# Will this change to a Trainium2 kernel pass its check?

The kernel runs 3 model parts in a row (granite350, mixerl, yuan) on the 8 cores of one Trainium2 chip. It is written with Tile and Bass and kept as a source tree under src/, which a build step joins into one file. The check builds it, runs it in the instruction-level simulator with the race detector on, and compares the outputs with a reference. The source before the change passes.

## The change

~~~diff
--- a/src/common/stream.py
+++ b/src/common/stream.py
@@ -6,25 +6,26 @@
         self.tc, self.nc, self.arena, self.n, self.batches = tc, tc.nc, arena, 0, 0
         self.sems = [tc.alloc_semaphore(f"ring{i}") for i in range(RINGS)]
         self.plan, self.tiles = [], {}
-    def add(self, name, shape, parts):
-        self.plan.append((name, shape, parts))
-    def batch(self, *items, behind=()):
+    def add(self, name, shape, parts, slot=None):
+        self.plan.append((name, shape, parts, len(self.plan) % SLOTS if slot is None else slot))
+    def batch(self, *items, behind=(), sent=()):
         self.batches += 1
         done = {}
         with self.tc.tile_critical(name=f"stream{self.batches}", done=done):
             if behind:
                 self.nc.sync.keepalive_nop([self.nc.sync.lower_ap(b[:]) for b in behind])
+                self.nc.sync.clobber_nop([self.nc.sync.lower_ap(b[:]) for b in sent])
             for item in items:
                 for eng, tile, sem, copies in self._upto(item) if isinstance(item, str) else [item]:
                     for out, src in copies:
                         eng.dma_start(out=out, in_=src).then_inc(sem, 16)
-                    done.setdefault((sem, 16 * len(copies)), []).extend([tile[:], *(b[:] for b in behind)])
-                    behind = ()
+                    done.setdefault((sem, 16 * len(copies)), []).extend([tile[:], *(b[:] for b in (*behind, *sent))])
+                    behind = sent = ()
     def _upto(self, last):
         name = None
         while name != last:
-            name, shape, parts = self.plan[self.n]
-            tile = self.tiles[name] = self.arena.place(name, shape, BF, SLOT * (self.n % SLOTS))
+            name, shape, parts, slot = self.plan[self.n]
+            tile = self.tiles[name] = self.arena.place(name, shape, BF, SLOT * slot)
             yield self.nc.sync, tile, self.sems[self.n % RINGS], [(part(tile), src) for src, part in parts]
             self.n += 1
 
--- a/src/granite350/mlp.py
+++ b/src/granite350/mlp.py
@@ -68,12 +68,13 @@
         pairs = [(m.hidT[:, 2 * b + f, i, :], w[:, i, 512 * n : 512 * n + 512]) for i in range(4)]
         mark = accumulate(S, nc, k.arena.bank(4 + 2 * b + n), pairs, first=f == 0, last=f == 1)
     return mark
-def down(S, nc, k):
+def down(S, nc, k, fill):
     m, ar = k.g, k.arena
     S.pe.wait(S.act, k.silu_done[3])
     own = _down(S, nc, k, 0, 0)
     flip(S, nc, k, 2)
     flip(S, nc, k, 3)
+    fill()
     S.dve.wait(S.pe, own)
     S.dve.mark(nc.vector.scalar_tensor_tensor(m.x1[:, 0:512], ar.bank(4), C.RESIDUAL, m.x1[:, 0:512], op0=ALU.mult, op1=ALU.add))
     for n, line in enumerate((S.act, S.dve)):
--- a/src/schedule.py
+++ b/src/schedule.py
@@ -40,8 +40,10 @@
     k.ss1, k.r1, k.ss2, k.r2 = (k.g.small[:, i : i + 1] for i in range(4))
     k.stream = Stream(ar, tc)
     granite_plan.loads(k.stream, k.w)
+    yuan_plan.loads_in(k.stream, yw, range(0, 2))
     mixer_plan.loads(k.stream, mw)
-    yuan_plan.loads(k.stream, yw)
+    yuan_plan.loads_in(k.stream, yw, range(2, 8))
+    yuan_plan.loads_down(k.stream, yw)
     k.beats = Beats(tc)
     k.sems = {n: tc.alloc_semaphore(f"in_{n}") for n in ("x", "cos", "sin", "gains", "late", "rows", *k.rows)}
     return k
@@ -64,19 +66,18 @@
         ex.send(g.vall[:], g.v[:], repeat="R (j i) f -> S (R i) j f", sizes={"i": 16})
         with k.beats.section("granite_query") as S:
             query.first(S, nc, k)
-        k.stream.batch("w_q1", "w_o1", gains[1], rows, *own, "w_down1", behind=(g.kall, g.vall))
+        k.stream.batch("w_q1", "w_o1", gains[1], rows, *own, "y_in1", behind=(g.kall, g.vall), sent=(g.kr, g.v))
         with k.beats.section("granite_own") as S:
             attention.run(S, nc, k)
             mixout.run(S, nc, k)
             mlp.own(S, nc, k)
         ex.pair(g.xr[:], g.xo[:])
-        k.stream.batch("y_in3", behind=(g.xr,))
+        k.stream.batch("y_in3", behind=(g.xr,), sent=(g.xo,))
         with k.beats.section("granite_other") as S:
             mlp.carry(k)
             S.act.wait(S.dve, c.turn_rows(S, nc, k.arena.bank(3)))
-            yuan_fold.run(S, nc, k, (0, 1), S.pool, nc.gpsimd)
-            mlp.hidden(S, nc, k, 1, lambda: yuan_fold.run(S, nc, k, (2, 3), S.dve, nc.vector))
-            mlp.down(S, nc, k)
+            mlp.hidden(S, nc, k, 1, lambda: yuan_fold.run(S, nc, k, (0, 1)))
+            mlp.down(S, nc, k, lambda: yuan_fold.run(S, nc, k, (2, 3)))
         ex.pair(g.got[:], g.part[:])
         k.stream.batch("y_in7")
         with k.beats.section("granite_rest") as S:
@@ -91,19 +92,19 @@
         with k.beats.section("mixer_wait") as S:
             mixer_fold.run(S, nc, k)
             between(S, nc, k)
-        fold(k, 4, 5, "dve")
+        fold(k, 4, 5)
         with k.beats.section("mixer_tokens") as S:
             tokens.run(S, nc, k)
         ex.send(m.x2full[:].rearrange("p c j f -> p c (j f)"), m.x2b[:].rearrange("p j f -> p (j f)"), repeat="R p f -> S p R f")
-        fold(k, 5, 7, "dve")
+        fold(k, 5, 7)
         waiting(k, 6, 60)
-        k.stream.batch("y_down2", behind=(m.x2full,))
+        k.stream.batch("y_down2", behind=(m.x2full,), sent=(m.x2b,))
         with k.beats.section("mixer_channels") as S:
             channels.first(S, nc, k)
         ex.send(flat(m.got[0]), flat(m.part[0], True), rearrange="R p (S f) -> S p R f")
         with k.beats.section("mixer_second_up") as S:
             channels.second_up(S, nc, k)
-        fold(k, 7, 8, "dve")
+        fold(k, 7, 8)
         waiting(k, 6, 40)
         with k.beats.section("mixer_output0") as S:
             output.run(S, nc, k, 0)
@@ -139,9 +140,9 @@
 def waiting(k, bank, count):
     with k.beats.section(f"warm{k.beats.k}") as S:
         warm.beat(S, k.nc, k, bank, count)
-def fold(k, a, b, line):
+def fold(k, a, b):
     with k.beats.section(f"yuan_fold{a}") as S:
-        yuan_fold.run(S, k.nc, k, range(a, b), getattr(S, line), getattr(S, line).eng)
+        yuan_fold.run(S, k.nc, k, range(a, b))
 def flat(tile, whole=False):
     return tile[:].rearrange("p c j f -> p (c j f)" if whole else "p c j f -> p c (j f)")
 def store(nc, k, outs):
--- a/src/yuan/fold.py
+++ b/src/yuan/fold.py
@@ -1,19 +1,11 @@
 from src.common.types import ACT, ALU
-def run(S, nc, k, blocks, line, eng):
+def run(S, nc, k, blocks):
     for i in blocks:
         w = k.stream.tiles[f"y_in{i}"]
         second = w[:, 2:4, :].rearrange("p a n -> p (a n)")
         first = w[:, 0:2, :].rearrange("p a n -> p (a n)")
-        last = nc.scalar.activation(second, second, ACT.Copy, scale=k.g_y[:, 8 + i : 9 + i])
-        if line is S.pool:
-            last = nc.scalar.activation(first, first, ACT.Copy, scale=k.g_y[:, i : i + 1])
-        line.wait(S.act, S.act.mark(last))
-        if line is S.pool:
-            line.mark(eng.tensor_tensor(first, first, second, op=ALU.add))
-        else:
-            line.mark(eng.scalar_tensor_tensor(first, first, k.g_y[:, i : i + 1], second, op0=ALU.mult, op1=ALU.add))
+        S.dve.wait(S.act, S.act.mark(nc.scalar.activation(second, second, ACT.Copy, scale=k.g_y[:, 8 + i : 9 + i])))
+        S.dve.mark(nc.vector.scalar_tensor_tensor(first, first, k.g_y[:, i : i + 1], second, op0=ALU.mult, op1=ALU.add))
         S.leave(S.act, w, k.consts.cols)
-        S.leave(line, w)
-        if line is S.dve:
-            S.leave(line, k.consts.cols)
+        S.leave(S.dve, w, k.consts.cols)
 
--- a/src/yuan/plan.py
+++ b/src/yuan/plan.py
@@ -24,18 +24,19 @@
         y0=recv(36352, "y0all", [128, 8, 1024]),
         y2=[recv(4096 * i, f"y2all{i}", [128, 8, 256]) for i in range(2)],
     )
-def loads(stream, w):
-    for i in range(8):
+def loads_in(stream, w, blocks):
+    for i in blocks:
         parts = []
         for half in range(2):
             for q, name in enumerate(("w_gate", "w_up")):
                 row = C.HALF * half + 128 * i
                 parts.append((w[name][row : row + 128, :], lambda t, n=2 * half + q: t[:, n, :]))
         stream.add(f"y_in{i}", [128, 4, C.OWN], parts)
+def loads_down(stream, w):
     for i in range(3):
         parts = []
         for q in range(2):
             a, n = C.HID[2 * i + q]
             parts.append((w["w_down"][a : a + n, :], lambda t, q=q, n=n: t[0:n, q, :]))
-        stream.add(f"y_down{i}", [128, 2, C.DIM], parts)
+        stream.add(f"y_down{i}", [128, 2, C.DIM], parts, slot=0 if i == 2 else None)
 
~~~

## Review

The change moves stream slots, adds a clobber of sent tiles and shifts the fold onto the vector engine. This first look asks how the stream places tiles, which ring count it uses, and how the batch registers its completion.

~~~text
$ cat -n src/common/stream.py | sed -n '1,40p'
1	from src.common.arena import SLOT, SLOTS
2	from src.common.types import BF
3	RINGS = 16
4	class Stream:
5	    def __init__(self, arena, tc):
6	        self.tc, self.nc, self.arena, self.n, self.batches = tc, tc.nc, arena, 0, 0
7	        self.sems = [tc.alloc_semaphore(f"ring{i}") for i in range(RINGS)]
8	        self.plan, self.tiles = [], {}
9	    def add(self, name, shape, parts):
10	        self.plan.append((name, shape, parts))
11	    def batch(self, *items, behind=()):
12	        self.batches += 1
13	        done = {}
14	        with self.tc.tile_critical(name=f"stream{self.batches}", done=done):
15	            if behind:
16	                self.nc.sync.keepalive_nop([self.nc.sync.lower_ap(b[:]) for b in behind])
17	            for item in items:
18	                for eng, tile, sem, copies in self._upto(item) if isinstance(item, str) else [item]:
19	                    for out, src in copies:
20	                        eng.dma_start(out=out, in_=src).then_inc(sem, 16)
21	                    done.setdefault((sem, 16 * len(copies)), []).extend([tile[:], *(b[:] for b in behind)])
22	                    behind = ()
23	    def _upto(self, last):
24	        name = None
25	        while name != last:
26	            name, shape, parts = self.plan[self.n]
27	            tile = self.tiles[name] = self.arena.place(name, shape, BF, SLOT * (self.n % SLOTS))
28	            yield self.nc.sync, tile, self.sems[self.n % RINGS], [(part(tile), src) for src, part in parts]
29	            self.n += 1
~~~

The stream places tile n at SLOT times n modulo SLOTS with ring semaphore n modulo 16, and done names only the tile and the first behind list. This look asks how the arena defines SLOT, SLOTS and place, and whether a placement releases older tiles.

~~~text
$ cat -n src/common/arena.py | sed -n '1,80p'
1	from src.common.types import F32, U8
2	SLOT, SLOTS = 8192, 13
3	RING, CONST, RECV, WORK = 0, 106496, 110592, 163328
4	END = 212832
5	CELLS = dict(
6	    x=2048, y0=2048, hT=2048, rope_a=4096, rope_b=4096, kr=512, v=512, qr=2048, vx=4160, kT=8192, qT=4096, p=4096,
7	    mixT=2048, mixN=2048, small=512, small2=512, xs=2080, xo=2080, part=2048,
8	)
9	class Arena:
10	    def __init__(self, nc, stack):
11	        self.nc = nc
12	        self.base = -(-nc.sbuf_base // 32) * 32
13	        stack.enter_context(nc.sbuf_tensor("arena", [128, END], U8))
14	        at, self.cells = WORK, {}
15	        for name, size in CELLS.items():
16	            self.cells[name] = (at, at + size)
17	            at += size
18	        assert at <= END, at
19	        self.pairs = [nc.alloc_psum_tensor(f"pair{i}", [128, 1024], F32) for i in range(4)]
20	    def place(self, name, shape, dtype, offset):
21	        return self.nc.alloc_sbuf_tensor_at(name, list(shape), dtype, offset=self.base + offset)
22	    def cell(self, cell, name, shape, dtype, at=0, wide=False):
23	        a, b = self.cells[cell]
24	        size = 4 if dtype == F32 else 2
25	        for d in shape[1:]:
26	            size *= d
27	        assert wide or a + at + size <= b, (name, at, size)
28	        return self.place(name, shape, dtype, a + at)
29	    def bank(self, i):
30	        return self.pairs[i // 2][:, 512 * (i % 2) : 512 * (i % 2) + 512]
31	class Region:
32	    def __init__(self, arena, start, end):
33	        self.arena, self.at, self.end = arena, start, end
34	    def __call__(self, name, shape, dtype, size):
35	        n = size
36	        for d in shape[1:]:
37	            n *= d
38	        t = self.arena.place(name, shape, dtype, self.at)
39	        self.at += -(-n // 32) * 32
40	        assert self.at <= self.end, (name, self.at, self.end)
41	        return t
~~~

The stream code leaves the order of batches to the schedule. This look asks in which order the schedule adds plan items, issues batches, runs sections and sends exchanges, so that slot numbers and lifetimes can be worked out.

~~~text
$ cat -n src/schedule.py | sed -n '1,80p'
1	from contextlib import ExitStack
2	from types import SimpleNamespace
3	import concourse.bass as bass
4	from src.common.arena import CONST, RECV, Arena, Region
5	from src.common.consts import Consts
6	from src.common.exchange import Exchange
7	from src.common.section import Beats
8	from src.common.stream import Stream
9	from src.common import warm
10	from src.common.types import BF
11	from src.granite350 import attention, front, mixout, mlp, query
12	from src.granite350 import config as granite_config
13	from src.granite350 import plan as granite_plan
14	from src.mixerl import channels, hand, output, tokens
15	from src.mixerl import fold as mixer_fold
16	from src.mixerl import plan as mixer_plan
17	from src.yuan import fold as yuan_fold
18	from src.yuan import hidden
19	from src.yuan import norm as yuan_norm
20	from src.yuan import output as yuan_output
21	from src.yuan import plan as yuan_plan
22	def setup(tc, ins, stack):
23	    nc = tc.nc
24	    k = SimpleNamespace(nc=nc)
25	    k.arena = ar = Arena(nc, stack)
26	    k.w = {n.removeprefix("granite350_"): v for n, v in ins.items() if n.startswith("granite350_")}
27	    mw = {n.removeprefix("mixerl_"): v for n, v in ins.items() if n.startswith("mixerl_")}
28	    yw = {n.removeprefix("yuan_"): v for n, v in ins.items() if n.startswith("yuan_")}
29	    k.pid_sp, k.pid_pool = nc.sync.partition_id(), nc.gpsimd.partition_id()
30	    k.g, k.m, k.y = granite_plan.tensors(ar), mixer_plan.tensors(ar), yuan_plan.tensors(ar)
31	    region = Region(ar, CONST, RECV)
32	    k.consts = c = Consts(region, granite_config.BIG)
33	    k.cos, k.sin = region("cos", [128, 32], BF, 2), region("sin", [128, 32], BF, 2)
34	    k.g_t, k.b_t, k.b_dn = (region(n, [128, 128], BF, 2) for n in ("g_t", "b_t", "b_dn"))
35	    k.b_c16 = region("b_c16", [128, 8], BF, 2)
36	    k.rows = {"g_t": (k.g_t, mw["g_t0"]), "b_t": (k.b_t, mw["b_t0"]), "b_dn": (k.b_dn, mw["b_c0down"])}
37	    k.g_a, k.g_m = (c.gain(k.w[n], granite_plan.ORDER) for n in ("g_a", "g_m"))
38	    k.g_c, k.b_c = (c.gain(mw[n], "(p k) -> p k") for n in ("g_c0", "b_c0"))
39	    k.b_tu, k.b_td, k.b_up, k.g_y = (c.turned(v) for v in (mw["b_tu0"], mw["b_td0"], mw["b_c0up"], yw["g_m"]))
40	    k.ss1, k.r1, k.ss2, k.r2 = (k.g.small[:, i : i + 1] for i in range(4))
41	    k.stream = Stream(ar, tc)
42	    granite_plan.loads(k.stream, k.w)
43	    mixer_plan.loads(k.stream, mw)
44	    yuan_plan.loads(k.stream, yw)
45	    k.beats = Beats(tc)
46	    k.sems = {n: tc.alloc_semaphore(f"in_{n}") for n in ("x", "cos", "sin", "gains", "late", "rows", *k.rows)}
47	    return k
48	def run(tc, ins, outs):
49	    nc = tc.nc
50	    with ExitStack() as stack:
51	        k = setup(tc, ins, stack)
52	        g, m, y, c = k.g, k.m, k.y, k.consts
53	        buffers = [g.kall, g.vall, g.xr, g.got, m.xt, m.ht, m.x2full, *m.got, *m.y1, *y.got, y.y0, *y.y2]
54	        stack.enter_context(tc.manual_schedule())
55	        ex = Exchange(tc, stack, buffers, 16)
56	        gains = [(eng, c.gains[i], k.sems[n], list(c.gain_loads(2 * i, 2 * i + 2))) for i, (eng, n) in enumerate(((nc.scalar, "gains"), (nc.sync, "late")))]
57	        rows = (nc.sync, c.raw, k.sems["rows"], list(c.row_loads()))
58	        own = [(nc.sync, tile, k.sems[n], [(tile[:], src[:].unsqueeze(0).broadcast_to((128, 128)))]) for n, (tile, src) in k.rows.items()]
59	        cos, sin = (front.own_rows(k, n, t) for n, t in (("cos", k.cos), ("sin", k.sin)))
60	        k.stream.batch(gains[0], front.own_rows(k, "x", g.x), "wkv", cos, sin, "w_q0")
61	        with k.beats.section("granite_front") as S:
62	            front.run(S, nc, k)
63	        ex.send(g.kall[:], g.kr[:], repeat="R (j i) f -> S (R i) j f", sizes={"i": 16})
64	        ex.send(g.vall[:], g.v[:], repeat="R (j i) f -> S (R i) j f", sizes={"i": 16})
65	        with k.beats.section("granite_query") as S:
66	            query.first(S, nc, k)
67	        k.stream.batch("w_q1", "w_o1", gains[1], rows, *own, "w_down1", behind=(g.kall, g.vall))
68	        with k.beats.section("granite_own") as S:
69	            attention.run(S, nc, k)
70	            mixout.run(S, nc, k)
71	            mlp.own(S, nc, k)
72	        ex.pair(g.xr[:], g.xo[:])
73	        k.stream.batch("y_in3", behind=(g.xr,))
74	        with k.beats.section("granite_other") as S:
75	            mlp.carry(k)
76	            S.act.wait(S.dve, c.turn_rows(S, nc, k.arena.bank(3)))
77	            yuan_fold.run(S, nc, k, (0, 1), S.pool, nc.gpsimd)
78	            mlp.hidden(S, nc, k, 1, lambda: yuan_fold.run(S, nc, k, (2, 3), S.dve, nc.vector))
79	            mlp.down(S, nc, k)
80	        ex.pair(g.got[:], g.part[:])
~~~

SLOTS is 13 of 8192 bytes, and place only allocates at an offset. This look asks which granite tiles enter the stream, in what order and size, and which buffers lie at which receive offsets.

~~~text
$ cat -n src/granite350/plan.py | sed -n '1,70p'
1	from types import SimpleNamespace
2	from src.common.arena import RECV
3	from src.common.types import BF, F32
4	ORDER = "(h p k) -> p h k"
5	def tensors(ar):
6	    def at(cell, name, shape, dtype=BF, at=0):
7	        return ar.cell(cell, "g_" + name, shape, dtype, at)
8	    return SimpleNamespace(
9	        x=at("x", "x", [128, 1024]),
10	        y0=at("y0", "y0", [128, 1024]),
11	        hT=at("hT", "hT", [128, 8, 128]),
12	        rope_a=at("rope_a", "rope_a", [128, 1024], F32),
13	        rope_b=at("rope_b", "rope_b", [128, 1024], F32),
14	        kr=at("kr", "kr", [128, 256]),
15	        v=at("v", "v", [128, 256]),
16	        qr=at("qr", "qr", [128, 1024]),
17	        vx=at("vx", "vx", [128, 8, 4, 65]),
18	        kT=at("kT", "kT", [128, 4, 8, 128]),
19	        qT=at("qT", "qT", [128, 4, 8, 4, 16]),
20	        p=[at("p", f"p{i}", [128, 512], at=1024 * i) for i in range(4)],
21	        mixT=at("mixT", "mixT", [128, 2, 4, 128]),
22	        mixN=at("mixN", "mixN", [128, 2, 4, 2, 64]),
23	        small=at("small", "small", [128, 64], F32),
24	        mrow=at("small", "mrow", [128, 16], at=256),
25	        junk0=at("mixT", "junk0", [128, 1024]),
26	        x1=at("rope_a", "x1", [128, 1024], F32),
27	        hidT=at("rope_b", "hidT", [128, 4, 4, 128]),
28	        x1b=at("qr", "x1b", [128, 1024]),
29	        xs=at("xs", "xs", [128, 1024]),
30	        xo=at("xo", "xo", [128, 1026]),
31	        sg=[at("p", f"sg{i}", [128, 512], F32, 2048 * i) for i in range(2)],
32	        hid=[at("mixN", f"hid{i}", [128, 512], at=1024 * i) for i in range(2)],
33	        junk=at("qT", "junk", [128, 1024]),
34	        part=at("part", "part", [128, 1024]),
35	        xr=ar.place("g_xr", [128, 1026], BF, RECV + 36352),
36	        got=ar.place("g_got", [128, 1024], BF, RECV + 36352 + 2080),
37	        kall=ar.place("g_kall", [128, 8, 256], BF, RECV),
38	        vall=ar.place("g_vall", [128, 8, 256], BF, RECV + 4096),
39	    )
40	def tile(x, t):
41	    return x.rearrange("p (h c k) -> p h k c", h=2, k=4)[:, t // 4, t % 4, :]
42	def loads(stream, w):
43	    def rows(name, h, cols=slice(0, 1024)):
44	        return w[name].rearrange("(h p k) n -> p h k n", h=2, k=4)[:, h, :, cols]
45	    kv = []
46	    for q, n in enumerate(("w_k", "w_v")):
47	        kv.append((w[n].rearrange("(h p k) n -> p h (k n)", h=2, k=4), lambda t, q=q: t[:, q].rearrange("p (h k) n -> p h (k n)", h=2)))
48	    stream.add("wkv", [128, 2, 8, 256], kv)
49	    for n in range(2):
50	        parts = [(rows("w_q", h, slice(512 * n, 512 * n + 512)), lambda t, h=h: t[:, 4 * h : 4 * h + 4, :]) for h in range(2)]
51	        stream.add(f"w_q{n}", [128, 8, 512], parts)
52	    wo = w["w_o"].rearrange("(kp kv g e) n -> kp kv e g n", kp=2, kv=2, g=4)
53	    for kp in range(2):
54	        stream.add(f"w_o{kp}", [128, 4, 1024], [(wo[kp, kv], lambda t, kv=kv: t[64 * kv : 64 * kv + 64]) for kv in range(2)])
55	    for name in ("w_gate", "w_up"):
56	        for h in range(2):
57	            stream.add(f"{name}{h}", [128, 4, 1024], [(rows(name, h), lambda t: t[:])])
58	    down = w["w_down"].rearrange("(f p k) n -> f p k n", f=2, k=4)
59	    for f in range(2):
60	        stream.add(f"w_down{f}", [128, 4, 1024], [(down[f], lambda t: t[:])])
~~~

This look asks which mixer tiles enter the stream and in what order, and their shapes and buffers.

~~~text
$ cat -n src/mixerl/plan.py | sed -n '1,70p'
1	from types import SimpleNamespace
2	from src.common.arena import RECV
3	from src.common.types import BF, F32
4	def tensors(ar):
5	    def at(cell, name, shape, dtype=BF, at=0, wide=False):
6	        return ar.cell(cell, "m_" + name, shape, dtype, at, wide)
7	    def recv(at, name, shape):
8	        return ar.place("m_" + name, shape, BF, RECV + at)
9	    return SimpleNamespace(
10	        hn=at("x", "hn", [128, 1024]),
11	        hj=[at("kT", f"hj{i}", [128, 1024], at=2048 * i) for i in range(3)],
12	        hT=at("qT", "hT", [128, 8, 384], wide=True),
13	        gc=at("vx", "gc", [128, 4, 384]),
14	        x2b=at("vx", "x2b", [128, 3, 128], at=3072),
15	        part=[at("rope_a", "part0", [128, 8, 2, 128]), at("hT", "part1", [128, 8, 1, 128])],
16	        gt=at("mixT", "gt", [128, 4, 128]),
17	        x2=at("part", "x2", [128, 3, 128], F32),
18	        y1o=[at("kr", "y1o0", [128, 2, 128]), at("v", "y1o1", [128, 1, 128])],
19	        small=at("small2", "small", [128, 64], F32),
20	        b_up=at("small2", "b_up", [128, 4], F32, 256),
21	        xt=recv(8192, "xt", [128, 3, 128]),
22	        ht=recv(8960, "ht", [128, 3, 128]),
23	        x2full=recv(9728, "x2full", [128, 8, 3, 128]),
24	        got=[recv(15872, "got0", [128, 8, 2, 128]), recv(19968, "got1", [128, 8, 1, 128])],
25	        y1=[recv(22016, "y1a", [128, 8, 2, 128]), recv(26112, "y1b", [128, 8, 1, 128])],
26	    )
27	def loads(stream, w):
28	    tok = [
29	        (w["w_tu0"].rearrange("(k p) n -> p k n", p=128), lambda t: t[:, 0:1536].rearrange("p (k n) -> p k n", k=3)),
30	        (w["w_td0"].rearrange("(k p) n -> p k n", p=128), lambda t: t[:, 1536:3072].rearrange("p (k n) -> p k n", k=4)),
31	    ]
32	    stream.add("m_tok", [128, 3072], tok)
33	    stream.add("m_up", [128, 8, 512], [(w["w_c0up"].rearrange("(p k) n -> p k n", p=128), lambda t: t[:])])
34	    stream.add("m_down", [128, 4, 1024], [(w["w_c0down"].rearrange("(k p) n -> p k n", p=128), lambda t: t[:])])
~~~

Slots now read: y_in0 and y_in1 take 11 and 12, the mixer tiles 0 to 2, y_down2 slot 0 after m_tok. Open hazards: contents of kr, v, xo and x2b after the clobber, send completion waits, fold order. The batch now clobbers the sent tiles g.kr, g.v, g.xo and m.x2b, which the exchange reads. This look asks how the exchange sends, what it waits for and what order it registers with Tile.

~~~text
$ cat -n src/common/exchange.py | sed -n '1,80p'
1	from concourse import mybir
2	from concourse.replica_groups import get_cc_xor_peer_info
3	from src.common.types import ALL, I32
4	class Exchange:
5	    def __init__(self, tc, stack, buffers, count):
6	        self.tc, self.k = tc, 0
7	        self.cc = stack.enter_context(tc.collective(replica_groups=ALL, shared_outs=[b[:] for b in buffers], sems=count))
8	    def send(self, out, src, **pattern):
9	        sem = self._next()
10	        inc = self.cc.remote_dma_broadcast_einops(out, src, remote_sem=sem, **pattern)
11	        self.cc.wait_inc(sem, inc, acquire=[out])
12	    def pair(self, out, src):
13	        sem = self._next()
14	        for arm in self.tc.SwitchCoreId([mybir.EngineType.Pool], n=128):
15	            peer = get_cc_xor_peer_info(arm.logical % 128, 1)
16	            self.cc.remote_dma(out.bitcast(I32), src.bitcast(I32), remote_sem=sem, pid=peer.peer_pid, routing_id=peer.peer_routing_id, dma_engine_mask=peer.peer_dma_mask)
17	        self.cc.wait_inc(sem, bin(peer.peer_dma_mask).count("1"), acquire=[out])
18	    def gather(self, out, src):
19	        sem = self._next()
20	        for arm in self.tc.SwitchCoreId([mybir.EngineType.Pool], n=128):
21	            core = arm.logical % 128
22	            rank = core % 8
23	            if rank:
24	                peer = get_cc_xor_peer_info(core, rank)
25	                self.cc.remote_dma(out[:, rank, :], src, remote_sem=sem, pid=peer.peer_pid, routing_id=peer.peer_routing_id, dma_engine_mask=peer.peer_dma_mask)
26	            else:
27	                masks = [get_cc_xor_peer_info(core + r, r).peer_dma_mask for r in range(1, 8)]
28	                self.cc.wait_inc(sem, sum(bin(m).count("1") for m in masks), acquire=[out])
29	    def _next(self):
30	        self.k += 1
31	        return self.cc.sems[self.k - 1]
~~~

The change places the fold callback inside mlp.down after two flips. This look asks what mlp.own, hidden and down do on each engine, and which banks and weights they use.

~~~text
$ cat -n src/granite350/mlp.py | sed -n '1,80p'
1	from src.common import transpose
2	from src.common.matmul import accumulate
3	from src.common.types import ACT, ALU, BF
4	from src.granite350 import config as C
5	from src.granite350.mixout import factors
6	def own(S, nc, k):
7	    m, ar = k.g, k.arena
8	    k.hid_ready, k.hidT_ready, k.flip_done, k.silu_done = {}, {}, {}, {}
9	    S.act.wait(S.pool, k.r2_ready)
10	    S.dve.wait(S.pool, k.r2_ready)
11	    hidden(S, nc, k, 0, ready=k.x1T_ready)
12	    S.leave(S.pe, m.xs, *[k.stream.tiles[f"{w}{h}"] for w in ("w_gate", "w_up") for h in range(2)], *ar.pairs)
13	    S.leave(S.dve, m.small, *m.hid, *m.sg, *ar.pairs)
14	    S.leave(S.act, m.small, *m.sg, *ar.pairs)
15	def carry(k):
16	    k.hid_ready = dict.fromkeys(k.hid_ready, 0)
17	    k.silu_done = dict.fromkeys(k.silu_done, 0)
18	def hidden(S, nc, k, b, fill=None, ready=(0, 0)):
19	    m = k.g
20	    rows, factor = ((m.xs, k.r2), (m.xr, factors(m.xr)))[b]
21	    for q, name in enumerate(("w_gate", "w_up")):
22	        marks = _products(S, nc, k, b, q, name, rows[:, 0:1024].rearrange("p (k t) -> p k t", k=8), ready)
23	        if b:
24	            S.leave(S.pe, *[k.stream.tiles[f"{name}{h}"] for h in range(2)])
25	        for n in range(2):
26	            (_silu, _product)[q](S, nc, k, 2 * b + n, marks[n], factor)
27	        if (b, q) == (1, 0):
28	            flip(S, nc, k, 0)
29	            flip(S, nc, k, 1)
30	            fill()
31	def _products(S, nc, k, b, q, name, rows, ready):
32	    marks = []
33	    for h in range(2):
34	        w = k.stream.tiles[f"{name}{h}"]
35	        S.pe.wait(S.dve, ready[h])
36	        for n in range(2):
37	            out = k.arena.bank(4 * b + 2 * q + n)
38	            marks.append(accumulate(S, nc, out, [(rows[:, 4 * h + i, :], w[:, i, 512 * n : 512 * n + 512]) for i in range(4)], first=h == 0, last=h == 1))
39	    return marks[2:]
40	def _silu(S, nc, k, f, mark, factor):
41	    m = k.g
42	    S.act.wait(S.pe, mark)
43	    S.act.wait(S.dve, k.hid_ready.get(f - 2, 0))
44	    bank = k.arena.bank(4 * (f // 2) + f % 2)
45	    k.silu_done[f] = S.act.mark(nc.scalar.activation(m.sg[f % 2][:], bank, ACT.Silu, scale=factor))
46	def _product(S, nc, k, f, mark, factor):
47	    m = k.g
48	    S.dve.wait(S.pe, mark)
49	    S.dve.wait(S.act, k.silu_done[f])
50	    S.dve.wait(S.pe, k.flip_done.get(f - 2, 0))
51	    bank = k.arena.bank(4 * (f // 2) + 2 + f % 2)
52	    k.hid_ready[f] = S.dve.mark(nc.vector.scalar_tensor_tensor(m.hid[f % 2][:], bank, factor, m.sg[f % 2][:], op0=ALU.mult, op1=ALU.mult))
53	def flip(S, nc, k, f):
54	    m, c = k.g, k.consts
55	    out = k.arena.bank(f).bitcast(BF)
56	    S.pe.wait(S.dve, k.hid_ready[f])
57	    S.pe.wait(S.act, k.silu_done[f])
58	    units = m.hid[f % 2][:].rearrange("p (c i) -> p i c", i=4)
59	    k.flip_done[f] = transpose.blocks(S, nc, c.ident, [out[:, 128 * i : 128 * i + 128] for i in range(4)], [units[:, i, :] for i in range(4)])
60	    line, copy = ((S.act, nc.scalar.copy), (S.dve, nc.vector.tensor_copy))[f % 2]
61	    line.wait(S.pe, k.flip_done[f])
62	    k.hidT_ready[f] = (line, line.mark(copy(m.hidT[:, f].rearrange("p k t -> p (k t)"), out[:, 0:512])))
63	def _down(S, nc, k, b, n):
64	    m = k.g
65	    for f in range(2):
66	        w = k.stream.tiles[f"w_down{f}"]
67	        S.pe.wait(*k.hidT_ready[2 * b + f])
68	        pairs = [(m.hidT[:, 2 * b + f, i, :], w[:, i, 512 * n : 512 * n + 512]) for i in range(4)]
69	        mark = accumulate(S, nc, k.arena.bank(4 + 2 * b + n), pairs, first=f == 0, last=f == 1)
70	    return mark
71	def down(S, nc, k):
72	    m, ar = k.g, k.arena
73	    S.pe.wait(S.act, k.silu_done[3])
74	    own = _down(S, nc, k, 0, 0)
75	    flip(S, nc, k, 2)
76	    flip(S, nc, k, 3)
77	    S.dve.wait(S.pe, own)
78	    S.dve.mark(nc.vector.scalar_tensor_tensor(m.x1[:, 0:512], ar.bank(4), C.RESIDUAL, m.x1[:, 0:512], op0=ALU.mult, op1=ALU.add))
79	    for n, line in enumerate((S.act, S.dve)):
80	        half = slice(512 * n, 512 * n + 512)
~~~

The clobber list raises the question whether a later instruction still reads g.kr, g.v, g.xo or m.x2b. This look asks for every use of the four tiles in src.

~~~text
$ grep -rnE '\.(kr|v|xo|x2b)\b' src
src/schedule.py:63:        ex.send(g.kall[:], g.kr[:], repeat="R (j i) f -> S (R i) j f", sizes={"i": 16})
src/schedule.py:64:        ex.send(g.vall[:], g.v[:], repeat="R (j i) f -> S (R i) j f", sizes={"i": 16})
src/schedule.py:72:        ex.pair(g.xr[:], g.xo[:])
src/schedule.py:97:        ex.send(m.x2full[:].rearrange("p c j f -> p c (j f)"), m.x2b[:].rearrange("p j f -> p (j f)"), repeat="R p f -> S p R f")
src/granite350/front.py:49:    S.dve.mark(rope.combine(nc.vector, m.kr[:], a, b))
src/granite350/front.py:52:    S.act.mark(nc.scalar.activation(m.v[:], ar.bank(3)[:, 0:256], ACT.Copy, scale=k.r1))
src/granite350/front.py:54:    S.leave(S.dve, m.hT, m.kr, m.rope_a, m.rope_b, m.vx, m.qT, m.kT, m.small, c.cols, c.gains[0], c.mask, c.zeros, k.cos, k.sin, *ar.pairs[0:3])
src/granite350/front.py:55:    S.leave(S.act, m.x, m.junk0, m.small, m.v, ar.pairs[1])
src/granite350/mixout.py:44:    nc.gpsimd.tensor_copy(m.xo[:, 0:1024], m.xs[:])
src/granite350/mixout.py:46:    S.pool.mark(nc.gpsimd.tensor_copy(factors(m.xo), k.r2))
src/granite350/mixout.py:50:    S.leave(S.pool, m.xs, m.xo, m.small, c.half)
src/mixerl/tokens.py:25:        last = nc.vector.scalar_tensor_tensor(m.x2b[:, j, :], ar.bank(4 + j)[:, 0:128], k.b_td[:, j : j + 1], m.xt[:, j, :], op0=ALU.add, op1=ALU.add)
src/mixerl/tokens.py:27:    S.leave(S.dve, m.x2b)
~~~

The grep showed that kr, v, xo and x2b are read by the exchange lines alone after their writers. m_tok moves to slot 0 and y_down2 follows it there. This look asks which engines read m_tok in tokens and whether the release list names it, together with x2b and its writer.

~~~text
$ cat -n src/mixerl/tokens.py | sed -n '1,40p'
1	from src.common.types import ACT, ALU
2	def run(S, nc, k):
3	    m, ar = k.m, k.arena
4	    for vec, op in ((k.g_t, ALU.mult), (k.b_t, ALU.add)):
5	        t = S.dve.settle(nc.vector.tensor_tensor(m.ht[:], m.ht[:], vec[:].unsqueeze(1).broadcast_to((128, 3, 128)), op=op))
6	    S.pe.wait(S.dve, t)
7	    w = k.stream.tiles["m_tok"]
8	    up, down = w[:, 0:1536].rearrange("p (k n) -> p k n", k=3), w[:, 1536:3072].rearrange("p (k n) -> p k n", k=4)
9	    gelu = []
10	    for n in range(4):
11	        out = ar.bank(n)[:, 0:128]
12	        for i in range(3):
13	            last = nc.tensor.matmul(out, lhsT=up[:, i, 128 * n : 128 * n + 128], rhs=m.ht[:, i, :], start=i == 0, stop=i == 2)
14	        S.act.wait(S.pe, S.pe.mark(last))
15	        gelu.append(S.act.mark(nc.scalar.activation(m.gt[:, n, :], out, ACT.Gelu_apprx_tanh, bias=k.b_tu[:, n : n + 1])))
16	    done = []
17	    for i in range(4):
18	        S.pe.wait(S.act, gelu[i])
19	        for j in range(3):
20	            last = nc.tensor.matmul(ar.bank(4 + j)[:, 0:128], lhsT=down[:, i, 128 * j : 128 * j + 128], rhs=m.gt[:, i, :], start=i == 0, stop=i == 3)
21	            if i == 3:
22	                done.append(S.pe.mark(last))
23	    for j in range(3):
24	        S.dve.wait(S.pe, done[j])
25	        last = nc.vector.scalar_tensor_tensor(m.x2b[:, j, :], ar.bank(4 + j)[:, 0:128], k.b_td[:, j : j + 1], m.xt[:, j, :], op0=ALU.add, op1=ALU.add)
26	    S.dve.mark(last)
27	    S.leave(S.dve, m.x2b)
28	    for j in range(3):
29	        last = nc.vector.scalar_tensor_tensor(m.x2[:, j, :], ar.bank(4 + j)[:, 0:128], k.b_td[:, j : j + 1], m.xt[:, j, :], op0=ALU.add, op1=ALU.add)
30	    S.dve.settle(last)
31	    S.dve.mark(nc.vector.tensor_tensor(m.x2[:], m.x2[:], k.b_dn[:].unsqueeze(1).broadcast_to((128, 3, 128)), op=ALU.add))
32	    S.leave(S.pe, w, m.ht, m.gt, *ar.pairs)
33	    S.leave(S.act, m.gt, k.consts.cols, *ar.pairs[0:2])
34	    S.leave(S.dve, m.ht, m.xt, m.x2, k.consts.cols, k.g_t, k.b_t, k.b_dn, *ar.pairs[2:4])
~~~

Slots 0 to 4 receive m_tok, m_up, m_down, y_in2 and y_in3 after the granite weights. This look asks which lines of src read streamed tiles and which release lists name them.

~~~text
$ grep -rnE 'stream\.tiles|\btiles\[|leave\(' src
src/schedule.py:137:    S.leave(S.pool, c.ident, c.ident32)
src/common/warm.py:8:    S.leave(S.pe, c.ident, c.zeros, k.arena.pairs[bank // 2])
src/common/section.py:29:    def leave(self, line, *tensors):
src/common/stream.py:27:            tile = self.tiles[name] = self.arena.place(name, shape, BF, SLOT * (self.n % SLOTS))
src/common/consts.py:57:        S.leave(S.pe, self.raw)
src/common/consts.py:58:        S.leave(S.dve, self.gains[1])
src/granite350/query.py:13:    S.leave(S.pe, m.hT, m.qr, k.consts.ident, k.consts.zeros, ar.pairs[0], ar.pairs[2], ar.pairs[3], k.stream.tiles["w_q0"])
src/granite350/query.py:14:    S.leave(S.dve, m.rope_a, m.rope_b, m.qr, m.qT, m.small, k.cos, k.sin, ar.pairs[0], ar.pairs[3])
src/granite350/query.py:15:    S.leave(S.act, m.qT, ar.pairs[3])
src/granite350/query.py:21:    wq = k.stream.tiles[f"w_q{n}"]
src/granite350/mlp.py:12:    S.leave(S.pe, m.xs, *[k.stream.tiles[f"{w}{h}"] for w in ("w_gate", "w_up") for h in range(2)], *ar.pairs)
src/granite350/mlp.py:13:    S.leave(S.dve, m.small, *m.hid, *m.sg, *ar.pairs)
src/granite350/mlp.py:14:    S.leave(S.act, m.small, *m.sg, *ar.pairs)
src/granite350/mlp.py:24:            S.leave(S.pe, *[k.stream.tiles[f"{name}{h}"] for h in range(2)])
src/granite350/mlp.py:34:        w = k.stream.tiles[f"{name}{h}"]
src/granite350/mlp.py:66:        w = k.stream.tiles[f"w_down{f}"]
src/granite350/mlp.py:86:    S.leave(S.pe, m.xr, m.hidT, *m.hid, k.consts.ident, *[k.stream.tiles[f"w_down{h}"] for h in range(2)], *ar.pairs)
src/granite350/mlp.py:87:    S.leave(S.dve, m.xr, m.x1, m.hidT, m.part, *m.hid, *m.sg, *ar.pairs)
src/granite350/mlp.py:88:    S.leave(S.act, m.xr, m.hidT, m.part, *m.sg, *ar.pairs)
src/granite350/mlp.py:94:    S.leave(S.pe, m.hidT, *[k.stream.tiles[f"w_down{h}"] for h in range(2)], ar.pairs[2])
src/granite350/mlp.py:95:    S.leave(S.dve, m.x1, ar.pairs[2])
src/granite350/mlp.py:102:    S.leave(S.dve, m.y0, m.got, m.x1)
src/granite350/front.py:37:    wkv = k.stream.tiles["wkv"]
src/granite350/front.py:53:    S.leave(S.pe, m.x, m.hT, wkv, c.ident, c.maskT, c.zeros, *ar.pairs[0:3])
src/granite350/front.py:54:    S.leave(S.dve, m.hT, m.kr, m.rope_a, m.rope_b, m.vx, m.qT, m.kT, m.small, c.cols, c.gains[0], c.mask, c.zeros, k.cos, k.sin, *ar.pairs[0:3])
src/granite350/front.py:55:    S.leave(S.act, m.x, m.junk0, m.small, m.v, ar.pairs[1])
src/granite350/front.py:56:    S.leave(S.pool, c.ident, c.half, c.tri, c.maskT, m.kT, m.small)
src/granite350/mixout.py:16:        wo = k.stream.tiles[f"w_o{kp}"]
src/granite350/mixout.py:20:    S.leave(S.pe, *[k.stream.tiles[f"w_o{n}"] for n in range(2)])
src/granite350/mixout.py:47:    S.leave(S.pe, m.mixT, m.x1b)
src/granite350/mixout.py:48:    S.leave(S.dve, m.xs, m.x, m.x1, m.x1b, c.cols)
src/granite350/mixout.py:49:    S.leave(S.act, m.x1b, m.junk, m.mixT)
src/granite350/mixout.py:50:    S.leave(S.pool, m.xs, m.xo, m.small, c.half)
src/granite350/attention.py:34:    S.leave(S.pe, m.hT, k.stream.tiles["w_q1"], m.kall, m.kT, m.qT, m.mrow, m.vx, m.qr, m.mixN, c.ident, c.mask, c.maskT, c.zeros, *m.p)
src/granite350/attention.py:35:    S.leave(S.act, m.kT, m.qT, *m.p)
src/granite350/attention.py:36:    S.leave(S.dve, m.kT, m.qT, m.mrow, m.mixN, m.mixT, m.small, m.rope_a, m.rope_b, k.cos, k.sin)
src/granite350/attention.py:37:    S.leave(S.pool, m.qr, m.rope_a, m.rope_b)
src/granite350/keys.py:17:    S.leave(S.pool, m.vx, m.vall)
src/mixerl/tokens.py:7:    w = k.stream.tiles["m_tok"]
src/mixerl/tokens.py:27:    S.leave(S.dve, m.x2b)
(79 lines in all)
~~~

This look asks for the lines of tile.py that define the collective context, its remote sends and the local semaphore that shows the end of a send.

~~~text
$ grep -rnE 'local_sem|class TileCollective|def remote_dma|def wait_inc|def remote_dma_broadcast' lib/concourse/tile.py
(library or docs, not printed)
~~~

The grep pointed to tile.py lines 603 to 652 for the collective context and its rules, and 738 to 752 for what wait_inc releases. This look asks what releases the source of a send that names no local semaphore.

~~~text
$ cat -n lib/concourse/tile.py | sed -n '608,687p'
(library or docs, not printed)
~~~

The lines show that a send without a local semaphore gets one of Tile's own completion semaphores, so the clobber has an end to wait for. The question left is whether the check agrees that slot reuse, the clobbers and the fold order stay covered.

## Verdict

1. The change loads y_in0 and y_in1 before the mixer weights, clobbers sent sources on the sync engine, and folds every block with ACT and DVE.
2. Memory: by plan order y_in0 and y_in1 take slots 11 and 12, m_tok, m_up and m_down slots 0 to 2, y_in2 and y_in3 slots 3 and 4. Slot 12 ends at 13 x 8192 = 106496 = CONST. y_down2, pinned to slot 0, follows m_tok, which tokens.py line 32 releases before that batch.
3. Slots 0 to 4 receive new tiles after wkv, w_q0, w_q1 and w_o were released (front.py 53, query.py 13, attention.py 34, mixout.py 20), so batch 3 waits for nothing in granite_other.
4. Clobber: kr, v, xo and x2b have no reader after their sends. Such a send without local_sem has a completion semaphore of Tile's; the sent tiles are listed in done under the ring semaphore of the first tile the batch loads. How Tile lowers clobber_nop was not read, so that stays open but likely sound.
5. Fold: ACT waits for turn_rows before it scales, and DVE waits for ACT, so the gains are ordered.
6. Order: the fold in down stands after both flip copies, so PE can go on. The loads of its blocks need no later work, so they close no cycle.
7. Clobber waits weigh most; the kernel likely passes.

Forecast: passes.

## The check

~~~text
tile_stack_granite350_mixerl_yuan.py: 37 modules, 1276 lines
Relative error of output 0 in the simulator: 1.540e-03
Relative error of output 1 in the simulator: 3.783e-03
Relative error of output 2 in the simulator: 4.885e-03
1 passed
~~~

## What the pass rests on

The check passed with relative errors of 1.540e-03, 3.783e-03 and 4.885e-03, so the slot reuse, clobbers and fold order held in that run. The pinned slot of y_down2 is the choice that keeps y_in0 alone in slot 11. The question now is how the kernel ends when y_down2 takes its default slot.

The pin slot=0 keeps y_down2 off slot 11. The new plan has 11 granite tiles first, so y_in0 is index 11 in slot 11, and y_down2 is index 24, whose default slot is 24 - 13 = 11. Batch y_down2 is written before mixer_channels, while yuan_hidden later reads y_in0 with PE. Without the pin the load waits for the folds of y_in0 and then overwrites its bytes, so hidden.py line 16 should read bytes last written through y_down2. The reader comes after the load, so likely no cycle of waits arises.

~~~diff
--- a/src/yuan/plan.py
+++ b/src/yuan/plan.py
@@ -38,5 +38,5 @@
         for q in range(2):
             a, n = C.HID[2 * i + q]
             parts.append((w["w_down"][a : a + n, :], lambda t, q=q, n=n: t[0:n, q, :]))
-        stream.add(f"y_down{i}", [128, 2, C.DIM], parts, slot=0 if i == 2 else None)
+        stream.add(f"y_down{i}", [128, 2, C.DIM], parts)
 
~~~

Bad read: the simulator likely stops at the PE matmul of hidden.py line 16 on y_in0, with a message that its bytes are uninitialized or potentially conflicting with y_down2.

~~~text
tile_stack_granite350_mixerl_yuan.py: 37 modules, 1276 lines
E   concourse.bass_interp.WorkerFailure: Worker process crashed during simulation: 1 (exit code 1), 5 (exit code 1), 6 (exit code 1), 8 (exit code 1)
E   Worker 1 raised RuntimeError: Attempt to read data for sbuf tensor timed_kernel/y_in0_409 (id: 115) accessed memory that's potentially conflicting with
E     - timed_kernel/y_down2_1674 (debug: Some(OpDebugInfo(OpDebugInfoData { op_name: None, tensorizer_id: None, filename: Some("tile_stack_granite350_mixerl_yuan.py"), lineno: Some(30), bass_funcname: Some("common_arena__Arena.place"), kernel_name: Some("test_tile_stack_granite350_mixerl_yuan:timed_kernel"), 
E    [len(self.mem_ids) = 128]
E   caused by RuntimeError: in instruction I-2010: OpDebugInfo(OpDebugInfoData { op_name: None, tensorizer_id: None, filename: Some("tile_stack_granite350_mixerl_yuan.py"), lineno: Some(314), bass_funcname: Some("common_matmul__accumulate"), kernel_name: Some("test_tile_stack_granite350_mixerl_yuan:timed_kernel"), 
E   (The other workers' errors are in this exception's `raised`, and on stderr.)
1 failed
~~~

## Why

In src/yuan/plan.py the change pins y_down2 to slot 0. Counted from 0, y_down2 is item 24 of the plan, so its default slot would be 24 - 13 = 11, where y_in0, item 11, now lies. The changed kernel passed. With the pin alone removed, the check failed: in an instruction from accumulate, a read of y_in0 met memory potentially conflicting with y_down2. This bears out the slot choice; the runs do not isolate the clobbers of kr, v, xo and x2b or the new places of the folds.

In both passing versions y_down2 shared the slot of m_tok, whose matmuls in mixer_tokens are written before the y_down2 batch, while the failing version put it over y_in0, which an instruction from accumulate still had to read.

Read before the verdict: src/common/stream.py:1-40, src/common/arena.py:1-80, src/schedule.py:1-80, src/granite350/plan.py:1-70, src/mixerl/plan.py:1-70, src/common/exchange.py:1-80, src/granite350/mlp.py:1-80, src/mixerl/tokens.py:1-40, lib/concourse/tile.py:608-687.
